# Will this change to a Trainium2 kernel pass its check?

The kernel runs 3 model parts in a row (mamba780, stable3, mt5d) on the 8 cores of one Trainium2 chip. It is written with Tile and Bass and kept as a source tree under src/, which a build step joins into one file. The check builds it, runs it in the instruction-level simulator with the race detector on, and compares the outputs with a reference. The source before the change passes.

## The change

~~~diff
--- a/src/schedule.py
+++ b/src/schedule.py
@@ -40,18 +40,18 @@
     fold.weights(core, s, 1)
     bias.add(2, warm)
     fold.weights(core, s, 2)
-    kt.pump(CHUNK)
     bias.diagonals(m.acts)
     bias_rows = bias.rows()
     cached = stable_plan.Values(core)
-    kt.pump(CHUNK, act_only=True)
+    kt.pump(CHUNK)
     xn = norm.normalized(core, s, y0)
+    kt.pump(4, act_only=True, banks=(0, 1, 6, 7))
+    h = norm.transposed(core, s, xn)
+    kt.pump(1, act_only=True)
+    rows, v = qkv.project(core, s, h, bias_rows)
     kt.pump(2, act_only=True)
-    h = norm.transposed(core, s, xn)
-    rows, v = qkv.project(core, s, h, bias_rows)
-    kt.pump(3, act_only=True)
     turned, prod, own = qkv.turned(core, s, rows)
-    kt.pump(2, act_only=True)
+    kt.pump(4, act_only=True)
     spread = scores.spread_queries(core, s, tab, turned, kt)
     out = stable_plan.Output(core)
     out.load("near")
@@ -81,15 +81,14 @@
     t.load_memory()
     t.load_qkv()
     t.load_memory_weights()
-    t.load_square("o")
     mix.chunk(2, cached)
     mix.group_total(1)
     mix.chunk(3, cached)
     mix.chunk(4, cached)
+    mix.chunk(5, cached)
     mix.group_total(2)
     mix.begin(new, v)
     mix.fold(values.FOLDS[0])
-    mix.chunk(5, cached)
     mix.fold(values.FOLDS[1])
     mix.fold(values.FOLDS[2])
     mixes = oproj.exchange(core, s, mix.out)
@@ -100,14 +99,15 @@
     Warmer(core, 7, "mixes").run(8)
     x2 = oproj.near(core, s, mixes, out, y0)
     stream.hold(x2)
+    t.load_square("o")
     t.load_square("cq")
     Warmer(core, 7, "x2").run(6)
     h, x0 = mt5_norm.first(core, t, x2)
     rows = mt5_self.project(core, t, h)
+    t.load_square("co")
     t.load_gate_up()
-    t.load_square("co")
+    t.load_down()
     out.load("far")
-    t.load_down()
     Warmer(core, 7, "qkv").run(6)
     xs = mt5_self.run(core, t, rows, x0, mask, h_self)
     keys, vals = mt5_memory.exchange(core, t, keys, vals)
--- a/src/stable3/fold.py
+++ b/src/stable3/fold.py
@@ -23,10 +23,10 @@
         nc.vector.tensor_copy(high[:], columns[:])
         nc.vector.scalar_tensor_tensor(low[:], high[:], -1.0, columns[:], op0=ALU.mult, op1=ALU.add)
         self.diag = spare.tile([BLOCK, BLOCKS, 2, BLOCK], BF, name="s_biasdiag")
-        for m in range(BLOCKS):
-            for i, part in enumerate((columns, low)):
-                dst = self.diag[:, m, i, :]
-                nc.vector.tensor_scalar(dst, ident[:BLOCK, :BLOCK], part[:BLOCK, m : m + 1], None, op0=ALU.mult)
+        shape = [BLOCK, BLOCKS, BLOCK]
+        eye = ident[:BLOCK, :BLOCK].unsqueeze(1).to_broadcast(shape)
+        for i, part in enumerate((columns, low)):
+            nc.vector.tensor_tensor(self.diag[:, :, i, :], eye, part[:BLOCK, :].unsqueeze(2).to_broadcast(shape), op=ALU.mult)
     def rows(self):
         core, nc, half = self.core, self.core.nc, WIDTH // 2
         ps = core.arena.bank(4, [c.B, 2, 512], name="s_biasrowps")
--- a/src/stable3/keys.py
+++ b/src/stable3/keys.py
@@ -13,7 +13,7 @@
     def block(self, pair, k):
         i = pair * c.BLOCKS + k
         return self.chunks[i // CHUNK_BLOCKS][:, i % CHUNK_BLOCKS, :]
-    def pump(self, units, act_only=False):
+    def pump(self, units, act_only=False, banks=(0, 1)):
         nc = self.core.nc
         for _ in range(min(units, UNITS - self.done)):
             first = self.done * PER_BANK
@@ -21,7 +21,7 @@
             if at == 0:
                 self.chunks.append(self.keys.transposed_chunk(chunk))
             flat = self.keys.raw[chunk][:].rearrange("p b f -> p (b f)")
-            ps = self.core.arena.bank(self.done % 2, [P, PER_BANK, P], BF, name=f"s_ktps{self.done}")
+            ps = self.core.arena.bank(banks[self.done % len(banks)], [P, PER_BANK, P], BF, name=f"s_ktps{self.done}")
             for j in range(PER_BANK):
                 transpose(self.core, ps[:, j, :], flat[:, (at + j) * P : (at + j + 1) * P])
             dst = self.chunks[chunk][:, at : at + PER_BANK, :]
--- a/src/stable3/softmax.py
+++ b/src/stable3/softmax.py
@@ -8,6 +8,7 @@
         self.core = core
         self.p = t([P, c.B * c.SLO, c.HEADS], BF, name="s_p")
         core.nc.gpsimd.memset(self.p[:], 0.0)
+        self.flat = t([P, c.B * c.SLO], BF, name="s_exp")
         self.part = t([P, c.B], F32, name="s_pmax")
         self.top = t([c.B, c.HEADS], F32, name="s_max")
         self.wide = t([c.B, c.HEADS, c.SHI], F32, name="s_maxwide")
@@ -29,9 +30,10 @@
         nc.tensor.transpose(ps[:], self.wide[bs, :, :].rearrange("b n s -> b (n s)"), core.consts.ident32[bs, bs])
         by_b, cols = self._by_b(g, s), self._cols(g)
         nc.vector.tensor_tensor(by_b, by_b, ps[:].unsqueeze(2).to_broadcast([P, GROUP, c.SLO]), op=ALU.subtract)
+        nc.scalar.activation(self.flat[:, cols], s[:, cols], ACT.Exp, scale=c.SCALE)
         for n in range(c.HEADS):
             rows = slice(n * c.SHI, (n + 1) * c.SHI)
-            nc.scalar.activation(self.p[rows, cols, n], s[rows, cols], ACT.Exp, scale=c.SCALE)
+            nc.vector.tensor_copy(self.p[rows, cols, n], self.flat[rows, cols])
     def _bs(self, g):
         return slice(g * GROUP, (g + 1) * GROUP)
     def _cols(self, g):
~~~

## Review

The diff reorders pumps, weight loads and one chunk in src/schedule.py and gives pump a banks argument with banks 0, 1, 6 and 7. Starting from the first hunk of src/schedule.py: what order do the pumps, the transposes, the projections and the spread of the queries have, and what stands around them?

~~~text
$ cat -n src/schedule.py | sed -n '1,80p'
1	from src.common.consts import Consts
2	from src.common.warm import Warmer
3	from src.mamba780 import layer as mamba
4	from src.mamba780 import outproj as mamba_out
5	from src.mamba780 import plan as mamba_plan
6	from src.mt5d import layer as mt5
7	from src.mt5d import memory as mt5_memory
8	from src.mt5d import norm as mt5_norm
9	from src.mt5d import plan as mt5_plan
10	from src.mt5d import selfattn as mt5_self
11	from src.mt5d.blocks import PAIRS, SLOTS, Heads
12	from src.stable3 import fold, norm, oproj, qkv, scores, softmax, tables, values
13	from src.stable3 import keys as stable_keys
14	from src.stable3 import plan as stable_plan
15	CHUNK = 5
16	def run(core):
17	    nc, stream = core.nc, core.stream
18	    nc.scalar.preload_act_table_set(Consts.LN_EXP)
19	    core.consts = Consts(core)
20	    m = mamba_plan.Weights(core)
21	    m_out = mamba_out.Output(core, m)
22	    s = stable_plan.Weights(core)
23	    for i in range(3):
24	        s.load(i)
25	    kt = stable_keys.Transposer(core)
26	    for i in range(6):
27	        kt.load(i)
28	    s.load_small(core)
29	    t_gains = mt5_plan.Gains(core)
30	    m_out.send(*mamba.front(core, m))
31	    warm = Warmer(core, 0, "fold")
32	    tab = tables.Tables(core, s)
33	    s.small_vectors(core)
34	    t_gains = t_gains.columns(core)
35	    bias = fold.Bias(core, s)
36	    bias.add(0, warm)
37	    fold.weights(core, s, 0, warm)
38	    y0 = m_out.finish()
39	    bias.add(1, warm)
40	    fold.weights(core, s, 1)
41	    bias.add(2, warm)
42	    fold.weights(core, s, 2)
43	    kt.pump(CHUNK)
44	    bias.diagonals(m.acts)
45	    bias_rows = bias.rows()
46	    cached = stable_plan.Values(core)
47	    kt.pump(CHUNK, act_only=True)
48	    xn = norm.normalized(core, s, y0)
49	    kt.pump(2, act_only=True)
50	    h = norm.transposed(core, s, xn)
51	    rows, v = qkv.project(core, s, h, bias_rows)
52	    kt.pump(3, act_only=True)
53	    turned, prod, own = qkv.turned(core, s, rows)
54	    kt.pump(2, act_only=True)
55	    spread = scores.spread_queries(core, s, tab, turned, kt)
56	    out = stable_plan.Output(core)
57	    out.load("near")
58	    own = qkv.own_scores(core, prod, own)
59	    sc, sm = scores.CacheScores(core, s, kt, spread), softmax.Softmax(core, s)
60	    mix = values.Mix(core, s, tab, sm.p)
61	    sc.chunk(CHUNK)
62	    sc.chunk(CHUNK)
63	    sm.row_parts(0, sc.out)
64	    sc.chunk()
65	    sm.row_maximum(0, own, 2)
66	    sc.chunk()
67	    sm.exponents(0, sc.out, 3)
68	    sm.row_parts(1, sc.out)
69	    sc.chunk()
70	    sm.row_maximum(1, own, 2)
71	    sc.chunk()
72	    sm.exponents(1, sc.out, 3)
73	    sm.row_parts(2, sc.out)
74	    mix.group_total(0)
75	    mix.chunk(0, cached)
76	    sm.row_maximum(2, own, 2)
77	    mix.chunk(1, cached)
78	    sm.exponents(2, sc.out, 3)
79	    new = sm.new_weights(own)
80	    t = mt5_plan.Weights(core, t_gains)
~~~

The kt.pump calls at lines 43 to 54 make 5+5+2+3+2=17 units before the change; the diff makes it 5+4+1+2+4=16, and kt is also passed to spread_queries at line 55. The diff edits src/stable3/keys.py: how many units exist, what do chunks and banks depend on, and who uses a block of keys?

~~~text
$ cat -n src/stable3/keys.py | sed -n '1,70p'
1	from src.common.transpose import transpose
2	from src.common.types import BF, P
3	from src.stable3 import config as c
4	from src.stable3 import plan
5	PER_BANK = 8
6	CHUNK_BLOCKS = plan.CHUNK // 2 * c.BLOCKS
7	UNITS = c.PAIRS * c.BLOCKS // PER_BANK
8	class Transposer:
9	    def __init__(self, core):
10	        self.core, self.keys = core, plan.Keys(core)
11	        self.done, self.chunks = 0, []
12	        self.load = self.keys.load
13	    def block(self, pair, k):
14	        i = pair * c.BLOCKS + k
15	        return self.chunks[i // CHUNK_BLOCKS][:, i % CHUNK_BLOCKS, :]
16	    def pump(self, units, act_only=False):
17	        nc = self.core.nc
18	        for _ in range(min(units, UNITS - self.done)):
19	            first = self.done * PER_BANK
20	            chunk, at = divmod(first, CHUNK_BLOCKS)
21	            if at == 0:
22	                self.chunks.append(self.keys.transposed_chunk(chunk))
23	            flat = self.keys.raw[chunk][:].rearrange("p b f -> p (b f)")
24	            ps = self.core.arena.bank(self.done % 2, [P, PER_BANK, P], BF, name=f"s_ktps{self.done}")
25	            for j in range(PER_BANK):
26	                transpose(self.core, ps[:, j, :], flat[:, (at + j) * P : (at + j + 1) * P])
27	            dst = self.chunks[chunk][:, at : at + PER_BANK, :]
28	            (nc.scalar.copy if act_only or self.done % 5 in (1, 3) else nc.vector.tensor_copy)(dst, ps[:])
29	            self.done += 1
~~~

Line 18 caps pump at UNITS, line 22 allocates a transposed chunk when a unit starts one, and the diff's line 24 indexes banks by done modulo their number, 4 in the call pump(4, ...), so units 5 to 8, which that call runs, take banks 1, 6, 7, 0. Following plan.Keys and plan.Values: where do transposed_chunk and the values lie?

~~~text
$ cat -n src/stable3/plan.py | sed -n '1,80p'
1	from src.common import stream, vectors
2	from src.common.types import BF, F32, P
3	from src.common.vectors import rows_of
4	from src.stable3 import config as c
5	CHUNK = 16
6	class Weights:
7	    def __init__(self, core):
8	        self.core, self.width = core, 3 * c.COLS
9	        region = core.arena.region("wqkv")
10	        self.small = core.arena.region("l2")
11	        self.late = core.arena.region("l2b")
12	        self.tiles, self.at = [], {}
13	        for i, (first, count) in enumerate(c.TILES):
14	            blocks = list(range(first, first + count))
15	            blocks += [k + c.KX for k in blocks if k + c.KX < c.KD]
16	            self.at.update({k: (i, n) for n, k in enumerate(blocks)})
17	            size = len(blocks) * self.width
18	            t = region.tile([P, size + 8], BF, name=f"s_wqkv{i}")
19	            core.nc.vector.memset(t[:, size:], 0.0)
20	            self.tiles.append(t)
21	    def load(self, i):
22	        t, (first, count) = self.tiles[i], c.TILES[i]
23	        parts = []
24	        for j, n in enumerate("qkv"):
25	            src = self.core.ins["stable3_w_" + n]
26	            for at, start in ((0, first),) + (((count, first + c.KX),) if first + c.KX < c.KD else ()):
27	                rows = stream.rows_by_block(src[start * P : (start + count) * P, :], P)
28	                dst = t[:, at * self.width : (at + count) * self.width].rearrange("p (k c) -> p k c", k=count)
29	                parts.append((dst[:, :, j * c.COLS : (j + 1) * c.COLS], rows))
30	        self.core.stream.load(t, *parts)
31	    def blocks_of(self, tile):
32	        return [k for k, (i, _) in self.at.items() if i == tile]
33	    def columns(self, k, first, last):
34	        tile, n = self.at[k]
35	        return self.tiles[tile][:, n * self.width + first : n * self.width + last]
36	    def load_small(self, core):
37	        ins, small = core.ins, core.consts.keep
38	        self.rows = small.tile([2 * c.KD, P], BF, name="s_rows")
39	        for i, n in enumerate(("g_a", "b_a")):
40	            stream.small(core, self.rows[i * c.KD : (i + 1) * c.KD, :], rows_of(ins["stable3_" + n]), "gpsimd")
41	        self.angle_row = small.tile([1, 2 * c.HALF], BF, name="s_anglerow")
42	        for i, n in enumerate(("cos", "sin")):
43	            stream.small(core, self.angle_row[:, i * c.HALF : (i + 1) * c.HALF], ins["stable3_" + n][:, :], "gpsimd")
44	    def small_vectors(self, core):
45	        nc, t = core.nc, self.small.tile
46	        ps = vectors.columns(core, self.rows, 6, "s_rowps")
47	        self.gains, self.gains32 = t([P, 2, c.KD], BF, name="s_gains"), t([P, 2, c.KD], F32, name="s_gains32")
48	        for tile in (self.gains, self.gains32):
49	            nc.vector.tensor_copy(tile[:].rearrange("p i k -> p (i k)"), ps[:])
50	        ps = vectors.on_all_partitions(core, self.angle_row, c.B, 6, "s_angleps")
51	        self.angles = t([c.B, 2, c.HALF], F32, name="s_angles")
52	        nc.vector.tensor_copy(self.angles[:].rearrange("b i e -> b (i e)"), ps[:])
53	def cache_view(cache, first, count):
54	    return cache[first : first + count].rearrange("b h (p s) e -> (h p) b (s e)", s=c.SLO)
55	SLOT = CHUNK * c.SLO * c.E * 2
56	class Keys:
57	    def __init__(self, core):
58	        self.core, self.at = core, core.arena.region("kt").at
59	        self.raw = []
60	        for i in range(c.B // CHUNK):
61	            t = core.arena.place(self.at + (i + 1) * SLOT, [P, CHUNK, c.SLO * c.E], BF, f"s_kin{i}")
62	            self.raw.append(t)
63	    def load(self, i):
64	        t = self.raw[i]
65	        self.core.stream.load(t, (t[:], cache_view(self.core.ins["stable3_k_past"], i * CHUNK, CHUNK)))
66	    def transposed_chunk(self, i):
67	        return self.core.arena.place(self.at + i * SLOT, [P, CHUNK // 2 * c.BLOCKS, P], BF, f"s_kt{i}")
68	class Values:
69	    def __init__(self, core):
70	        region = core.arena.region("vc")
71	        self.chunks = []
72	        for i in range(c.B // CHUNK):
73	            if i == c.B // CHUNK - 1:
74	                region = core.arena.region("vlast")
75	            t = region.tile([P, CHUNK, c.SLO * c.E], BF, name=f"s_v{i}")
76	            core.stream.load(t, (t[:], cache_view(core.ins["stable3_v_past"], i * CHUNK, CHUNK)))
77	            self.chunks.append(t)
78	    def block(self, pair, k):
79	        first = pair * 2 % CHUNK
80	        t = self.chunks[pair * 2 // CHUNK]
~~~

Lines 61 and 67 put s_kt{i} at slot i and s_kin{i} at slot i+1, so s_kt{i} takes the slot of s_kin{i-1}; lines 70 to 76 put the values in regions vc and vlast. spread_queries at src/schedule.py:55 receives kt: does src/stable3/scores.py pump the remaining units, and in which banks do its tiles lie?

~~~text
$ cat -n src/stable3/scores.py | sed -n '1,70p'
1	from src.common.matmul import BankGroup
2	from src.common.types import ACT, ALU, BF, F32, P
3	from src.stable3 import config as c
4	PAIRS_A_BANK = 16
5	PAIRS_A_CHUNK = 8
6	def spread_queries(core, w, tables, turned, kt):
7	    nc = core.nc
8	    out = w.small.tile([P, len(c.PARTS), c.PAIRS, c.HEADS], BF, name="s_qspread")
9	    for k in range(c.BLOCKS):
10	        if k > 1:
11	            kt.pump(1)
12	        ps = core.arena.bank(2 + k % 3, [P, c.PAIRS, 2, c.HEADS], name=f"s_qsps{k}")
13	        nc.tensor.matmul(ps[:], lhsT=tables.spread_block(k), rhs=turned[:], start=True, stop=True)
14	        for part in range(c.FIRST_PART[k], c.FIRST_PART[k + 1]):
15	            src = ps[:, :, c.PARTS[part][1] // c.SLO, :]
16	            mask = tables.holds[:, part : part + 1]
17	            if part % 2:
18	                nc.scalar.activation(out[:, part, :, :], src, ACT.Copy, scale=mask)
19	            else:
20	                nc.vector.tensor_scalar(out[:, part, :, :], src, mask, None, op0=ALU.mult)
21	    return out
22	class CacheScores:
23	    def __init__(self, core, w, kt, queries):
24	        self.core, self.kt, self.queries = core, kt, queries
25	        self.out = w.small.tile([P, c.B * c.SLO], F32, name="s_s")
26	        self.chunks = 0
27	    def chunk(self, units=0):
28	        pairs = range(self.chunks * PAIRS_A_CHUNK, (self.chunks + 1) * PAIRS_A_CHUNK)
29	        bank = pairs[0] // PAIRS_A_BANK
30	        if pairs[0] % PAIRS_A_BANK == 0:
31	            self.ps = self.core.arena.bank(5 + bank, [P, PAIRS_A_BANK, c.COMBOS, c.HEADS], name=f"s_sps{bank}")
32	            self.add = BankGroup(self.core.nc, PAIRS_A_BANK * c.BLOCKS)
33	        for i, pair in enumerate(pairs):
34	            self.kt.pump((i + 1) * units // len(pairs) - i * units // len(pairs))
35	            for k in range(c.BLOCKS):
36	                combos = c.combos(k)
37	                self.add(
38	                    self.ps[:, pair % PAIRS_A_BANK, combos[0] : combos[-1] + 1, :],
39	                    self.kt.block(pair, k),
40	                    self.queries[:, c.FIRST_PART[k] : c.FIRST_PART[k + 1], pair, :],
41	                )
42	        self.chunks += 1
43	        if pairs[-1] % PAIRS_A_BANK == PAIRS_A_BANK - 1:
44	            self._own_heads(bank)
45	    def _own_heads(self, bank):
46	        nc = self.core.nc
47	        flat = self.ps[:].rearrange("p a c n -> p (a c) n")
48	        cols = slice(bank * PAIRS_A_BANK * c.COMBOS, (bank + 1) * PAIRS_A_BANK * c.COMBOS)
49	        for n in range(c.HEADS):
50	            rows = slice(n * c.SHI, (n + 1) * c.SHI)
51	            (nc.vector.tensor_copy if n % 2 else nc.scalar.copy)(self.out[rows, cols], flat[rows, :, n])
~~~

Line 11 pumps once for each k above 1 and line 34 spreads units over the pairs. The diff keeps one pump(CHUNK) before pump(4, ...), and unit 9, pumped next with the default banks, takes bank 1. The diff's 16 against 17 may leave a unit undone. Which complete list of pumps and which values of BLOCKS, PAIRS and B does src/ give?

~~~text
$ grep -rnE 'pump\(|\bBLOCKS = |\bBLOCKS, |\bPAIRS\b.*=|\bSLO\b.*=|^B\b.*=|\bCOMBOS\b.*=|\bE\b *=|\bUNITS\b|arena\.bank\(' src
src/stable3/norm.py:26:        ps = core.arena.bank(bank, [P, blocks, P], BF, name=f"s_xt{bank}")
src/stable3/config.py:2:B = 96
src/stable3/config.py:7:E = 80
src/stable3/config.py:13:SLO = 4
src/stable3/config.py:15:PAIRS = B // 2
src/stable3/config.py:16:BLOCKS = 5
src/stable3/config.py:17:COMBOS = 8
src/stable3/values.py:14:        self.total = core.arena.bank(5, [P, c.B, c.HEADS], name="s_lps")
src/stable3/values.py:16:        self.folded = core.arena.over("s_qspread", [P, c.PAIRS, parts, c.HEADS], BF, name="s_pv")
src/stable3/values.py:32:        self.sums = core.arena.bank(0, [P, c.PAIRS, 2, c.HEADS], name="s_ops")
src/stable3/values.py:39:        ps = core.arena.bank((4, 7, 2)[i % 3], [P, PAIRS_A_CHUNK, parts, c.HEADS], name=f"s_pvps{i}")
src/stable3/tables.py:7:        grid = small.tile([P, c.BLOCKS, c.COMBOS], F32, name="s_grid")
src/stable3/tables.py:19:        self.spread = small.tile([c.E, c.COMBOS, c.E], BF, name="s_spread")
src/stable3/tables.py:21:        self.fold = small.tile([P, c.BLOCKS, P], BF, name="s_fold")
src/stable3/tables.py:23:        ps = core.arena.bank(7, [P, c.BLOCKS, c.E], BF, name="s_foldps")
src/stable3/plan.py:67:        return self.core.arena.place(self.at + i * SLOT, [P, CHUNK // 2 * c.BLOCKS, P], BF, f"s_kt{i}")
src/stable3/plan.py:75:            t = region.tile([P, CHUNK, c.SLO * c.E], BF, name=f"s_v{i}")
src/stable3/fold.py:6:BLOCKS = WIDTH // BLOCK
src/stable3/fold.py:10:        self.ps = core.arena.bank(3, [P, BLOCKS], name="s_biasps")
src/stable3/fold.py:25:        self.diag = spare.tile([BLOCK, BLOCKS, 2, BLOCK], BF, name="s_biasdiag")
src/stable3/fold.py:32:        ps = core.arena.bank(4, [c.B, 2, 512], name="s_biasrowps")
src/stable3/scores.py:8:    out = w.small.tile([P, len(c.PARTS), c.PAIRS, c.HEADS], BF, name="s_qspread")
src/stable3/scores.py:11:            kt.pump(1)
src/stable3/scores.py:12:        ps = core.arena.bank(2 + k % 3, [P, c.PAIRS, 2, c.HEADS], name=f"s_qsps{k}")
src/stable3/scores.py:25:        self.out = w.small.tile([P, c.B * c.SLO], F32, name="s_s")
src/stable3/scores.py:31:            self.ps = self.core.arena.bank(5 + bank, [P, PAIRS_A_BANK, c.COMBOS, c.HEADS], name=f"s_sps{bank}")
src/stable3/scores.py:34:            self.kt.pump((i + 1) * units // len(pairs) - i * units // len(pairs))
src/stable3/softmax.py:9:        self.p = t([P, c.B * c.SLO, c.HEADS], BF, name="s_p")
src/stable3/softmax.py:20:        ps = self.core.arena.bank(bank, [c.B, c.HEADS, c.SHI], name=f"s_maxps{g}")
src/stable3/softmax.py:28:        ps = core.arena.bank(bank, [P, GROUP], name=f"s_maxrow{g}")
src/stable3/softmax.py:31:        nc.vector.tensor_tensor(by_b, by_b, ps[:].unsqueeze(2).to_broadcast([P, GROUP, c.SLO]), op=ALU.subtract)
src/stable3/qkv.py:8:    ps = core.arena.bank(4, [c.B, 2, 512], name="s_qkvps")
src/stable3/qkv.py:33:    ps = core.arena.bank(6, [c.E, c.HEADS, c.B], BF, name="s_qtps")
src/stable3/oproj.py:15:    ps = core.arena.bank(5, [P, c.NEAR], name="s_nearps")
src/stable3/oproj.py:29:            self.ps = self.core.arena.bank(0, [P, c.FAR], name="s_farps")
src/stable3/keys.py:7:UNITS = c.PAIRS * c.BLOCKS // PER_BANK
src/stable3/keys.py:16:    def pump(self, units, act_only=False):
src/stable3/keys.py:18:        for _ in range(min(units, UNITS - self.done)):
src/stable3/keys.py:24:            ps = self.core.arena.bank(self.done % 2, [P, PER_BANK, P], BF, name=f"s_ktps{self.done}")
src/mamba780/mix.py:7:    ps = core.arena.bank(6, [P, c.T], name="m_linkps")
(76 lines in all)
~~~

The list gave BLOCKS 5 and PAIRS 96/2=48, so UNITS is 48*5/8=30; it stopped at 40 of 76 lines, so the pumps are not all shown. Before: 17 plus 3 in spread_queries plus 5+5 in sc.chunk makes 30; after: 16+3+10=29. Does any other line of src/ pump, touch done or call the Warmer, and where does acts lie?

~~~text
$ grep -rnE 'pump|\.done\b|class Warmer|Warmer\(|acts\b|def (bank|place|region|over)\b' src
src/stable3/scores.py:11:            kt.pump(1)
src/stable3/scores.py:34:            self.kt.pump((i + 1) * units // len(pairs) - i * units // len(pairs))
src/stable3/oproj.py:26:        self.done, self.heads = 0, c.D // c.E
src/stable3/oproj.py:28:        if self.done == 0:
src/stable3/oproj.py:32:        for h in range(self.done, self.done + self.heads // 2):
src/stable3/oproj.py:35:        self.done += self.heads // 2
src/stable3/keys.py:11:        self.done, self.chunks = 0, []
src/stable3/keys.py:16:    def pump(self, units, act_only=False):
src/stable3/keys.py:18:        for _ in range(min(units, UNITS - self.done)):
src/stable3/keys.py:19:            first = self.done * PER_BANK
src/stable3/keys.py:24:            ps = self.core.arena.bank(self.done % 2, [P, PER_BANK, P], BF, name=f"s_ktps{self.done}")
src/stable3/keys.py:28:            (nc.scalar.copy if act_only or self.done % 5 in (1, 3) else nc.vector.tensor_copy)(dst, ps[:])
src/stable3/keys.py:29:            self.done += 1
src/mamba780/mix.py:9:    link = w.acts.tile([P, c.T], BF, name="m_link")
src/mamba780/mix.py:17:    out = w.acts.tile([P, c.HEADS, c.E], BF, name="m_vdt")
src/mamba780/mix.py:22:    out = w.acts.tile([P, c.VB], F32, name="m_skip")
src/mamba780/mix.py:28:    nc, t = core.nc, w.acts.tile
src/mamba780/mix.py:41:    nc, t = core.nc, w.acts.tile
src/mamba780/mix.py:53:    sums = w.acts.tile([P, 2], BF, name="m_sums")
src/mamba780/inproj.py:8:    xg = w.acts.tile([P, c.KD, c.T], BF, name="m_xg")
src/mamba780/inproj.py:17:    total = w.acts.tile([P, 1], F32, name="m_ss")
src/mamba780/inproj.py:18:    junk = w.acts.tile([P, c.D], BF, name="m_junk")
src/mamba780/inproj.py:20:    r = w.acts.tile([P, 1], F32, name="m_r")
src/mamba780/inproj.py:22:    diag = w.acts.tile([P, P], F32, name="m_rdiag")
src/mamba780/inproj.py:25:    spread = w.acts.tile([P, c.T], F32, name="m_rspread")
src/mamba780/inproj.py:30:        self.xg, self.weight, self.blocks, self.done = xg, weight, blocks, 0
src/mamba780/inproj.py:34:        for k in range(self.done, min(self.done + count, c.KD)):
src/mamba780/inproj.py:37:        self.done += count
src/mamba780/layer.py:9:    warm = Warmer(core, 0, "front")
src/mamba780/layer.py:33:    gate = w.acts.tile([P, c.VB, c.T], BF, name="m_gate")
src/mamba780/decay.py:5:    nc, t = core.nc, w.acts.tile
src/mamba780/decay.py:19:    nc, a, t, upto = core.nc, core.arena, w.acts.tile, core.consts.upto_bf
src/mamba780/plan.py:8:        mw, acts = core.arena.region("mw"), core.arena.region("l1")
src/mamba780/plan.py:9:        self.acts = acts
src/mamba780/plan.py:11:        self.x = acts.tile([P, c.D], BF, name="m_x")
src/mamba780/plan.py:12:        self.w_dt_rows = acts.tile([c.KD, P * c.HEADS], BF, name="m_wdtrows")
src/mamba780/plan.py:26:        ins, acts = core.ins, self.acts
src/mamba780/plan.py:27:        self.rows = acts.tile([c.TAP_ROWS + c.VB + c.KD, P], BF, name="m_rows")
src/mamba780/plan.py:34:        self.head_row = acts.tile([1, 3 * c.HEADS], BF, name="m_headrow")
src/mamba780/vectors.py:8:        nc, t = core.nc, w.acts.tile
(85 lines in all)
~~~

The lines gave pump calls at scores.py:11 and 34 and diag's home in region l1, but stopped at 40 of 85 lines and did not show s_exp, the bank holders or src/schedule.py. Does a narrow search of the whole of src/ for pump, UNITS, Transposer and kt give a complete list, with any further place that could do unit 29?

~~~text
$ grep -rnE 'pump\(|UNITS|Transposer|\bkt\b|def bank|def place|def over|def region' src
src/stable3/layer.py:2:def run(core, w, kt):
src/stable3/layer.py:14:    s = scores.cache_scores(core, w, kt, spread)
src/stable3/plan.py:58:        self.core, self.at = core, core.arena.region("kt").at
src/stable3/scores.py:6:def spread_queries(core, w, tables, turned, kt):
src/stable3/scores.py:11:            kt.pump(1)
src/stable3/scores.py:23:    def __init__(self, core, w, kt, queries):
src/stable3/scores.py:24:        self.core, self.kt, self.queries = core, kt, queries
src/stable3/scores.py:34:            self.kt.pump((i + 1) * units // len(pairs) - i * units // len(pairs))
src/stable3/scores.py:39:                    self.kt.block(pair, k),
src/stable3/keys.py:7:UNITS = c.PAIRS * c.BLOCKS // PER_BANK
src/stable3/keys.py:8:class Transposer:
src/stable3/keys.py:16:    def pump(self, units, act_only=False):
src/stable3/keys.py:18:        for _ in range(min(units, UNITS - self.done)):
src/schedule.py:25:    kt = stable_keys.Transposer(core)
src/schedule.py:27:        kt.load(i)
src/schedule.py:43:    kt.pump(CHUNK)
src/schedule.py:47:    kt.pump(CHUNK, act_only=True)
src/schedule.py:49:    kt.pump(2, act_only=True)
src/schedule.py:52:    kt.pump(3, act_only=True)
src/schedule.py:54:    kt.pump(2, act_only=True)
src/schedule.py:55:    spread = scores.spread_queries(core, s, tab, turned, kt)
src/schedule.py:59:    sc, sm = scores.CacheScores(core, s, kt, spread), softmax.Softmax(core, s)
src/common/arena.py:4:    "kt": (0, 71_680),
src/common/arena.py:37:    def region(self, name):
src/common/arena.py:39:    def place(self, offset, shape, dtype, name):
src/common/arena.py:42:    def over(self, old, shape, dtype=BF, name=None):
src/common/arena.py:46:    def bank(self, first, shape, dtype=F32, name=None):
src/mt5d/blocks.py:37:    def place(self, src):
src/build.py:181:    def place(name):
~~~

The complete list has pumps at schedule.py:43, 47, 49, 52, 54 and scores.py:11 and 34, so nothing shown does unit 29. Which bytes do kt, l1, l2, l2b, vc and vlast take, does a region check its end (s_exp, s_biasdiag), and how does bank hold a tile?

~~~text
$ cat -n src/common/arena.py | sed -n '1,75p'
1	from src.common.types import BF, BYTES, F32
2	BANK = 2048
3	SBUF_PLAN = {
4	    "kt": (0, 71_680),
5	    "vc": (71_680, 51_200),
6	    "vlast": (61_440, 10_240),
7	    "l1": (71_680, 51_200),
8	    "wqkv": (122_880, 38_496),
9	    "so": (122_880, 20_480),
10	    "l2b": (143_360, 17_920),
11	    "mw": (161_376, 33_952),
12	    "l2": (161_376, 33_952),
13	    "keep": (195_328, 17_248),
14	    "tw": (0, 61_440),
15	    "tm": (71_680, 51_200),
16	    "l3": (161_376, 33_952),
17	}
18	def size_of(shape, dtype):
19	    need = BYTES[dtype]
20	    for n in shape[1:]:
21	        need *= n
22	    return -(-need // 32) * 32
23	class Region:
24	    def __init__(self, arena, name):
25	        self.arena, self.name = arena, name
26	        self.at, self.size = SBUF_PLAN[name]
27	        self.end = self.at + self.size
28	    def tile(self, shape, dtype=BF, name=None):
29	        need = size_of(shape, dtype)
30	        assert self.at + need <= self.end, f"region {self.name} is full at {name}: {need} > {self.end - self.at}"
31	        offset, self.at = self.at, self.at + need
32	        return self.arena.place(offset, shape, dtype, name)
33	class Arena:
34	    def __init__(self, sbuf, psum):
35	        self.sbuf, self.psum = sbuf, psum
36	        self.places = {}
37	    def region(self, name):
38	        return Region(self, name)
39	    def place(self, offset, shape, dtype, name):
40	        self.places[name] = (offset, size_of(shape, dtype))
41	        return self.sbuf.tile(list(shape), dtype, offset=offset, name=name)
42	    def over(self, old, shape, dtype=BF, name=None):
43	        at, size = self.places[old]
44	        assert size_of(shape, dtype) <= size, f"{name} does not fit over {old}"
45	        return self.place(at, shape, dtype, name)
46	    def bank(self, first, shape, dtype=F32, name=None):
47	        return self.psum.tile(list(shape), dtype, offset=first * BANK, name=name)
~~~

arena.py:4-7 give kt 0 to 71680 and vlast at 61440; a slot is 16*4*80*2=10240 bytes, so s_kin5 and s_v5 both start at 61440 and s_kt5 at 51200, on s_kin4's bytes. A region asserts its end. Unit 29 would leave s_kt5 blocks 32 to 39 unwritten: how does the library treat a read of unwritten bytes, at build or in simulation?

~~~text
$ grep -rnE '[Uu]ninit|[Uu]nwritten|never written|not written|before (it is|being) written|stale|without a writ|no writer' lib/concourse
(library or docs, not printed)
~~~

The search did not show the treatment itself, but named a switch for uninitialised reads in lib/concourse/timeline_sim.py at 176 and 287, on by default at 176. Where is that switch used, and does the simulator mark the bytes of an old tile as invalid when another tile takes its place, so that the 8 unwritten blocks of s_kt5 would be caught?

~~~text
$ grep -rnE 'uninitialized_reads|[Uu]ninitialized|poison|read of (a )?released|another tensor|owner of the byte|last writer' lib/concourse
(library or docs, not printed)
~~~

The stub bass_interp_rust.pyi at 453 to 465 says that reads of unwritten bytes or of another tensor's raise, by default. What could stop the kernel earlier is still open: the moved loads of o, co, gate_up, down and far. Following load_square and load_down from the diff, where does src/mt5d/plan.py put those weights, and over whose bytes?

~~~text
$ cat -n src/mt5d/plan.py | sed -n '1,80p'
1	from src.common import stream, vectors
2	from src.common.types import BF, CORES, P
3	from src.mt5d import config as c
4	class Gains:
5	    def __init__(self, core):
6	        self.rows = core.consts.keep.tile([3 * c.KD, P], BF, name="t_rows")
7	        for i, n in enumerate(("g_a", "g_c", "g_m")):
8	            stream.small(core, self.rows[i * c.KD : (i + 1) * c.KD, :], vectors.rows_of(core.ins["mt5d_" + n]), "gpsimd")
9	    def columns(self, core):
10	        ps = vectors.columns(core, self.rows, 6, "t_rowps")
11	        out = core.consts.keep.tile([P, 3, c.KD], BF, name="t_gains")
12	        core.nc.vector.tensor_copy(out[:].rearrange("p i j -> p (i j)"), ps[:])
13	        return out
14	class Weights:
15	    def __init__(self, core, gains):
16	        self.core = core
17	        self.region, self.mem_side = core.arena.region("tw"), core.arena.region("tm")
18	        self.acts = core.arena.region("l3")
19	        self.w = {}
20	        self.gains = gains
21	    def load_qkv(self):
22	        w = self.w["qkv"] = self.region.tile([P, 3, c.KD, c.COLS], BF, name="t_wqkv")
23	        parts = [(w[:, i, :, :], stream.rows_by_block(self._dram(n), P)) for i, n in enumerate("qkv")]
24	        self.core.stream.load(w, *parts)
25	    def load_memory(self):
26	        load = self.core.stream.load
27	        self.mem = self.region.tile([P, c.MB, c.D], BF, name="t_mem")
28	        load(self.mem, (self.mem[:], self.core.ins["mt5d_mem"].rearrange("(p m) d -> p m d", m=c.MB)))
29	    def load_memory_weights(self):
30	        load = self.core.stream.load
31	        for n in ("ck", "cv"):
32	            w = self.w[n] = self.region.tile([P, c.KD, c.SLOT], BF, name="t_w" + n)
33	            load(w, (w[:], stream.rows_by_block(self._dram(n), P)))
34	    def load_square(self, n):
35	        if n == "co":
36	            w = self.w[n] = self.region.tile([c.SLOT, CORES * c.D], BF, name="t_wco")
37	            src = stream.rows_by_block(self._dram(n), c.SLOT)
38	            self.core.stream.load(w, (w[:].rearrange("p (j c) -> p j c", j=CORES), src))
39	            return
40	        size = c.KD * c.D
41	        w = self.region.tile([P, size + c.PAD], BF, name="t_w" + n)
42	        if n == "cq":
43	            self.core.nc.gpsimd.memset(w[:, size:], 0.0)
44	        self.w[n] = w
45	        dst = w[:, :size].rearrange("p (j c) -> p j c", j=c.KD)
46	        self.core.stream.load(w, (dst, stream.rows_by_block(self._dram(n), P)))
47	    def load_gate_up(self):
48	        load = self.core.stream.load
49	        for n in ("gate", "up"):
50	            w = self.w[n] = self.region.tile([P, c.KD, c.HID], BF, name="t_w" + n)
51	            load(w, (w[:], stream.rows_by_block(self._dram(n), P)))
52	    def load_down(self):
53	        load = self.core.stream.load
54	        w = self.w["down"] = self.region.tile([P, CORES * c.HB, c.COLS], BF, name="t_wdown")
55	        load(w, (w[:], stream.rows_by_block(self._dram("down"), P)))
56	    def _dram(self, n):
57	        return self.core.ins["mt5d_w_" + n][:, :]
~~~

The lines put mem, qkv, ck, cv, o, cq, gate, up, co and down in region tw, bytes 0 to 61440, over the kt slots; what frees those slots for each load was not shown. The diff adds s_exp of 96*4*2=768 bytes. Which tiles and dimensions fill the 33952 bytes of l2 under src/stable3, and does s_exp fit?

~~~text
$ grep -rnE 'small\.tile\(|\bt\(\[|t = .*(small|late)\.tile|late\.tile|^(HEADS|SHI|KD|HALF|COLS|PARTS|D|KX) ?=' src/stable3
src/stable3/norm.py:7:    nc, t = core.nc, w.small.tile
src/stable3/norm.py:10:    stats = t([P, pieces, 6], F32, name="s_stats")
src/stable3/norm.py:15:    moments = t([P, 2], F32, name="s_moments")
src/stable3/norm.py:17:    r = t([P, 1], F32, name="s_r")
src/stable3/norm.py:19:    out = t([P, flat.shape[1]], BF, name="s_xn")
src/stable3/norm.py:24:    h = w.small.tile([P, c.KX, c.B], BF, name="s_h")
src/stable3/config.py:4:D = 2560
src/stable3/config.py:6:HEADS = 32 // CORES
src/stable3/config.py:8:COLS = HEADS * E
src/stable3/config.py:9:KD = 20
src/stable3/config.py:10:KX = 12
src/stable3/config.py:12:HALF = 10
src/stable3/config.py:14:SHI = 32
src/stable3/config.py:26:PARTS = [(k, combo) for k in range(BLOCKS) for combo in combos(k)]
src/stable3/values.py:10:        nc, t, parts = core.nc, w.late.tile, len(c.PARTS)
src/stable3/values.py:17:        self.out = t([c.E, c.HEADS, c.B], BF, name="s_mix")
src/stable3/values.py:23:        core, nc, t, parts = self.core, self.core.nc, self.w.late.tile, len(c.PARTS)
src/stable3/values.py:24:        diag = t([c.B, c.HEADS, c.B], BF, name="s_pdiag")
src/stable3/values.py:29:        self.inverse = t([c.E, c.B, c.HEADS], F32, name="s_linv")
src/stable3/tables.py:7:        grid = small.tile([P, c.BLOCKS, c.COMBOS], F32, name="s_grid")
src/stable3/tables.py:15:        self.holds = small.tile([P, len(c.PARTS)], F32, name="s_holds")
src/stable3/tables.py:19:        self.spread = small.tile([c.E, c.COMBOS, c.E], BF, name="s_spread")
src/stable3/tables.py:21:        self.fold = small.tile([P, c.BLOCKS, P], BF, name="s_fold")
src/stable3/plan.py:38:        self.rows = small.tile([2 * c.KD, P], BF, name="s_rows")
src/stable3/plan.py:41:        self.angle_row = small.tile([1, 2 * c.HALF], BF, name="s_anglerow")
src/stable3/plan.py:45:        nc, t = core.nc, self.small.tile
src/stable3/plan.py:47:        self.gains, self.gains32 = t([P, 2, c.KD], BF, name="s_gains"), t([P, 2, c.KD], F32, name="s_gains32")
src/stable3/plan.py:51:        self.angles = t([c.B, 2, c.HALF], F32, name="s_angles")
src/stable3/fold.py:33:        rows = self.w.small.tile([c.B, WIDTH], F32, name="s_biasrows")
src/stable3/scores.py:8:    out = w.small.tile([P, len(c.PARTS), c.PAIRS, c.HEADS], BF, name="s_qspread")
src/stable3/scores.py:25:        self.out = w.small.tile([P, c.B * c.SLO], F32, name="s_s")
src/stable3/softmax.py:7:        t = w.small.tile
src/stable3/softmax.py:9:        self.p = t([P, c.B * c.SLO, c.HEADS], BF, name="s_p")
src/stable3/softmax.py:11:        self.part = t([P, c.B], F32, name="s_pmax")
src/stable3/softmax.py:12:        self.top = t([c.B, c.HEADS], F32, name="s_max")
src/stable3/softmax.py:13:        self.wide = t([c.B, c.HEADS, c.SHI], F32, name="s_maxwide")
src/stable3/softmax.py:14:        self.new = t([c.B, c.HEADS], F32, name="s_pnew")
src/stable3/qkv.py:7:    nc, t = core.nc, w.small.tile
src/stable3/qkv.py:9:    out = t([c.B, 3 * c.COLS], F32, name="s_qkv")
src/stable3/qkv.py:14:    v = t([c.B, c.COLS + P - c.E], BF, name="s_v")
(48 lines in all)
~~~

The lines name l2 tiles but stopped at 40 of 48, so whether s_exp fits the 33952 bytes was not shown; s_qspread, s_s, s_p and s_qkv are among them. The load and bank waits also stay open. The count of key units is closed at 29 of 30. Does the check report a bad read of s_kt5, or something earlier?

## Verdict

1. The change replaces the pumps at src/schedule.py:43, 47, 49, 52 and 54, 5+5+2+3+2=17 units, by 5+4+1+2+4=16. 2. spread_queries adds 3 (src/stable3/scores.py:10-11, k=2 to 4 of BLOCKS=5), and the two sc.chunk(CHUNK) add 5+5 (schedule.py:61-62, scores.py:34). The grep for pump( over src/ shows no other caller. 3. UNITS is 48*5/8=30 (src/stable3/keys.py:7). Before: 17+3+10=30. Now: 16+3+10=29. 4. Unit 29 would write blocks 232 to 239, which are blocks 32 to 39 of s_kt5, 40 blocks wide. The sixth sc.chunk (schedule.py:71) reads pairs 40 to 47, blocks 200 to 239, through keys.py:13-15, so it reads 8 blocks that nothing has written; units=0 there, so no pump comes first. 5. s_kt5 lies at 5*10240=51200, where s_kin4 lay (src/stable3/plan.py:61 and 67), so those bytes hold another tensor's data. The stub bass_interp_rust.pyi says such reads raise by default. 6. Still open: the room for s_exp in l2 (list incomplete), the waits of the moved loads on the stream (their region tw was read, their releases were not), the waits on banks 6 and 7, and the vector work in softmax. An earlier stop by one of these is possible but weighs less than the certain missing unit. Outcome: bad read.

Forecast: bad read.

## The check

~~~text
tile_stack_mamba780_stable3_mt5d.py: 44 modules, 1663 lines
E   concourse.bass_interp.WorkerFailure: Worker process crashed during simulation: 1 (exit code 1), 2 (exit code 1), 3 (exit code 1), 4 (exit code 1), 5 (exit code 1), 6 (exit code 1), 7 (exit code 1), 8 (exit code 1)
E   Worker 1 raised RuntimeError: Attempt to read data for sbuf tensor s_kt5_1455 (id: 129) accessed memory that's potentially conflicting with
E     - s_kin4_250 (debug: Some(OpDebugInfo(OpDebugInfoData { op_name: None, tensorizer_id: None, filename: Some("tile_stack_mamba780_stable3_mt5d.py"), lineno: Some(55), bass_funcname: Some("common_arena__Arena.place"), kernel_name: Some("test_tile_stack_mamba780_stable3_mt5d:timed_kernel"), 
E    [len(self.mem_ids) = 208]
E   caused by RuntimeError: in instruction I-4277: OpDebugInfo(OpDebugInfoData { op_name: None, tensorizer_id: None, filename: Some("tile_stack_mamba780_stable3_mt5d.py"), lineno: Some(343), bass_funcname: Some("common_matmul__BankGroup.__call__"), kernel_name: Some("test_tile_stack_mamba780_stable3_mt5d:timed_kernel"), 
E   (The other workers' errors are in this exception's `raised`, and on stderr.)
1 failed
~~~

## Finding the cause

The check names a matmul in BankGroup that reads s_kt5 bytes still last written as s_kin4, which fits the count of 29 units out of 30. Which exact pump lines does the changed src/schedule.py hold between the fold and spread_queries, so that one unit can be given back?

~~~text
$ cat -n src/schedule.py | sed -n '38,80p'
38	    y0 = m_out.finish()
39	    bias.add(1, warm)
40	    fold.weights(core, s, 1)
41	    bias.add(2, warm)
42	    fold.weights(core, s, 2)
43	    bias.diagonals(m.acts)
44	    bias_rows = bias.rows()
45	    cached = stable_plan.Values(core)
46	    kt.pump(CHUNK)
47	    xn = norm.normalized(core, s, y0)
48	    kt.pump(4, act_only=True, banks=(0, 1, 6, 7))
49	    h = norm.transposed(core, s, xn)
50	    kt.pump(1, act_only=True)
51	    rows, v = qkv.project(core, s, h, bias_rows)
52	    kt.pump(2, act_only=True)
53	    turned, prod, own = qkv.turned(core, s, rows)
54	    kt.pump(4, act_only=True)
55	    spread = scores.spread_queries(core, s, tab, turned, kt)
56	    out = stable_plan.Output(core)
57	    out.load("near")
58	    own = qkv.own_scores(core, prod, own)
59	    sc, sm = scores.CacheScores(core, s, kt, spread), softmax.Softmax(core, s)
60	    mix = values.Mix(core, s, tab, sm.p)
61	    sc.chunk(CHUNK)
62	    sc.chunk(CHUNK)
63	    sm.row_parts(0, sc.out)
64	    sc.chunk()
65	    sm.row_maximum(0, own, 2)
66	    sc.chunk()
67	    sm.exponents(0, sc.out, 3)
68	    sm.row_parts(1, sc.out)
69	    sc.chunk()
70	    sm.row_maximum(1, own, 2)
71	    sc.chunk()
72	    sm.exponents(1, sc.out, 3)
73	    sm.row_parts(2, sc.out)
74	    mix.group_total(0)
75	    mix.chunk(0, cached)
76	    sm.row_maximum(2, own, 2)
77	    mix.chunk(1, cached)
78	    sm.exponents(2, sc.out, 3)
79	    new = sm.new_weights(own)
80	    t = mt5_plan.Weights(core, t_gains)
~~~

Lines 46, 48, 50, 52 and 54 show 5+4+1+2+4=16 units before spread_queries, so the missing unit is in the printed source. Giving line 54 a fifth unit makes 17, as before the change, and leaves the new places and banks of the pumps alone. Does the check then find every block of s_kt5 written?

The message names a read of s_kt5 in BankGroup.__call__ whose bytes were last written as s_kin4. Lines 61 and 67 of src/stable3/plan.py place s_kin4 and s_kt5 in the same slot. The changed src/schedule.py pumps 5+4+1+2+4=16 units at lines 46, 48, 50, 52 and 54, where 17 were pumped before. spread_queries adds 3 and the two sc.chunk(CHUNK) at lines 61 and 62 add 10, so 29 of the 30 units are done. Unit 29, blocks 32 to 39 of s_kt5, is never transposed, because the sc.chunk calls at lines 64 to 71 pump nothing. The sixth sc.chunk at line 71 multiplies those blocks all the same and meets the raw keys of s_kin4. The new pump counts in src/schedule.py set it off.

~~~diff
--- a/src/schedule.py
+++ b/src/schedule.py
@@ -51,7 +51,7 @@
     rows, v = qkv.project(core, s, h, bias_rows)
     kt.pump(2, act_only=True)
     turned, prod, own = qkv.turned(core, s, rows)
-    kt.pump(4, act_only=True)
+    kt.pump(5, act_only=True)
     spread = scores.spread_queries(core, s, tab, turned, kt)
     out = stable_plan.Output(core)
     out.load("near")
~~~

The scores now read s_kt5 with all 30 units written, and the bad read is likely gone. The kernel likely passes; a remaining risk is a wait between the moved weight loads and the slots in region tw, which was not worked through on the lines.

~~~text
tile_stack_mamba780_stable3_mt5d.py: 44 modules, 1663 lines
Relative error of output 0 in the simulator: 4.538e-03
Relative error of output 1 in the simulator: 5.563e-03
Relative error of output 2 in the simulator: 8.384e-03
1 passed
~~~

## Why

The change cuts the key units that src/schedule.py pumps before spread_queries from 5+5+2+3+2=17 to 5+4+1+2+4=16. spread_queries adds 3 and the two sc.chunk(CHUNK) calls add 10, so 29 of the 30 units in src/stable3/keys.py are done. Unit 29, blocks 32 to 39 of s_kt5, stays unwritten, yet the sixth sc.chunk reads those blocks. src/stable3/plan.py places s_kt5 in the slot of s_kin4, and worker 1's message in the failed run names these two tiles. Raising only the pump at line 54 from 4 to 5 gave a run that passed, with the rest of the change kept, which bears out the count. Here, pumps totalling 29 units left s_kt5 incomplete and failed, while the source before the change and the patched version, both totalling 30, pass.

Read before the verdict: src/schedule.py:1-80, src/stable3/keys.py:1-70, src/stable3/plan.py:1-80, src/stable3/scores.py:1-70, src/common/arena.py:1-75, src/mt5d/plan.py:1-80.
